# Will this change to a Trainium2 kernel pass its check?

The kernel runs 3 model parts in a row (unet, mamba780, pythia1b) on the 8 cores of one Trainium2 chip. It is written with Tile and Bass and kept as a source tree under src/, which a build step joins into one file. The check builds it, runs it in the instruction-level simulator with the race detector on, and compares the outputs with a reference. The source before the change passes.

## The change

~~~diff
--- a/src/mamba/output.py
+++ b/src/mamba/output.py
@@ -35,7 +35,7 @@
     mm.then_inc(k.sem("mo.pe24"), 1)
     a.wait_ge(k.sem("mo.pe24"), 1)
     a.copy(s["p24"][:], bank[0:96, :]).then_inc(k.sem("mo.p24"), 1)
-    here, sent = k.sem("mg.r24"), k.sem("mg.l")
+    here, sent = k.sem("mg.r24"), k.sem("agl0")
     p.wait_ge(k.sem("mg.sq"), 1)
     to_all(k, s["ssg24"][:].unsqueeze(2), s["ssq"][128 - LAST : 128, 2:3], "R p i -> S p R i", here, sent)
     p.wait_ge(k.sem("mo.p24"), 1)
--- a/src/mamba/plan.py
+++ b/src/mamba/plan.py
@@ -11,7 +11,6 @@
 PLAN += pack("UG", 0, [("rx", (ROWS, 3, CH), BF), ("r24", (96, 2, CH), BF), ("link", (P, 384), BF), ("put2", (P, 2, 128), BF), ("pb", (P, 2, CH), BF),
                        ("ssg24", (LAST, 8), F32), ("ssr", (96, 8, 3), F32)])
 PLAN += pack("UG", 9216, [("yb", (P, 3, 512), BF)])
-PLAN += pack("UG", 15360, [("p24", (96, 512), BF)])
 PLAN += pack("MA", 7680, [("rb", (P, 3, CH), BF)])
 PLAN += pack("UA", 6400, [
     ("E", (P, 18, 128), BF), ("vald", (P, 3, MINE), BF), ("vald2", (P, 2, MINE), BF), ("S1", (P, MINE), BF), ("S2", (P, MINE), BF),
@@ -31,7 +30,7 @@
     ("f2", (P, 12), F32), ("f3", (P, 6), F32)])
 PLAN += pack("UG", 12288, [("pb2", (P, CH), BF)])
 PLAN += pack("MA", 16992, [("rxs", (96, 3, 512), BF)])
-PLAN += pack("MW", 23552, [("vald3", (P, MINE), BF), ("pgs", (32, 384), BF)])
+PLAN += pack("MW", 23552, [("vald3", (P, MINE), BF), ("pgs", (32, 384), BF), ("p24", (96, 512), BF)])
 FIRST = UNET_LOADS
 L_U, L_UX, L_KP, L_Z, L_ZX, L_O = range(FIRST, FIRST + 6)
 LOADS = FIRST + 6
--- a/src/mamba/rows.py
+++ b/src/mamba/rows.py
@@ -3,7 +3,7 @@
 from src.common.roots import by_pool
 from src.mamba.config import CH, EPS, INNER, ROWS
 BLOCKS = (2, 1, 0)
-WHO = "ddaaaaaaa"
+WHO = "daaaaaaaa"
 def residual(k):
     s, p = k.sb, k.pool
     p.wait_ge(k.sem("un.y"), 4)
--- a/src/mamba/ssd.py
+++ b/src/mamba/ssd.py
@@ -1,8 +1,8 @@
 from src.common.kernel import ALU, BF
 from src.mamba.config import HEAD, HEADS, MINE
-INSIDE, CARRIED_PE, CARRIED_DV = {2: 5, 1: 8, 0: 9}, {2: 6, 1: 10}, {2: 11, 1: 13}
-FIRST_DV = {2: 6, 1: 8, 0: 10}
-STATE_DV, STATE_PE, COPIED_DV = {2: 5, 1: 7}, {2: 4, 1: 7}, {2: 9, 1: 12}
+INSIDE, CARRIED_PE, CARRIED_DV = {2: 5, 1: 9, 0: 10}, {2: 6, 1: 8}, {2: 6, 1: 9}
+FIRST_DV = {2: 4, 1: 11, 0: 13}
+STATE_DV, STATE_PE, COPIED_DV = {2: 3, 1: 7}, {2: 4, 1: 7}, {2: 5, 1: 8}
 def heads(ap):
     return ap.rearrange("p (h e) -> p h e", h=HEADS)
 def over(col, c, n):
@@ -18,9 +18,10 @@
     a.copy(s["link"][:], bank[:, 0:384]).then_inc(k.sem("ms.ac"), 1)
     v.wait_ge(k.sem("ms.ac"), 1)
     v.wait_ge(k.sem("mf.ac"), 18)
-    for c in (2, 1, 0):
-        e = s["E"][:, 6 * c : 6 * c + 6]
-        v.tensor_tensor(e, e, s["link"][:, 128 * c : 128 * c + 128].unsqueeze(1).to_broadcast([128, HEADS, 128]), ALU.mult).then_inc(k.sem("ms.dv"), 1)
+    linked(k, 2)
+def linked(k, c):
+    e = k.sb["E"][:, 6 * c : 6 * c + 6]
+    k.dve.tensor_tensor(e, e, k.sb["link"][:, 128 * c : 128 * c + 128].unsqueeze(1).to_broadcast([128, HEADS, 128]), ALU.mult).then_inc(k.sem("ms.dv"), 1)
 def turn(k):
     s, pe, sp = k.sb, k.pe, k.sem("ms.pe")
     b4, b5, eye = k.ps[4][:].bitcast(BF), k.ps[5][:].bitcast(BF), s["eye_bf"]
@@ -47,11 +48,11 @@
     v.tensor_tensor(heads(s["vald2"][:, 1]), turned(k, 1), over(s["f2"], 1, HEAD), ALU.mult).then_inc(dv, 1)
     v.wait_ge(k.sem("ms.ac"), 2)
     v.tensor_tensor(heads(s["vald"][:, 2]), turned(k, 2), over(s["dt"], 2, HEAD), ALU.mult).then_inc(dv, 1)
+def values1(k):
+    k.dve.tensor_tensor(heads(k.sb["vald2"][:, 0]), turned(k, 0), over(k.sb["f2"], 0, HEAD), ALU.mult).then_inc(k.sem("ms.dv"), 1)
 def late_values(k, c):
-    s, v, dv = k.sb, k.dve, k.sem("ms.dv")
-    if c == 1:
-        v.tensor_tensor(heads(s["vald2"][:, 0]), turned(k, 0), over(s["f2"], 0, HEAD), ALU.mult).then_inc(dv, 1)
-    v.tensor_tensor(heads(s["vald"][:, c]), turned(k, c), over(s["dt"], c, HEAD), ALU.mult).then_inc(dv, 1)
+    linked(k, c)
+    k.dve.tensor_tensor(heads(k.sb["vald"][:, c]), turned(k, c), over(k.sb["dt"], c, HEAD), ALU.mult).then_inc(k.sem("ms.dv"), 1)
 def state(k, n, bank):
     s, pe = k.sb, k.pe
     pe.wait_ge(k.sem("ms.dv"), STATE_DV[n])
--- a/src/schedule.py
+++ b/src/schedule.py
@@ -100,64 +100,64 @@
     for x in (1, 2, 3):
         m_conv.taps(k, x)
         m_conv.activate(k, x)
+    proj.gate(k, b[6], 2, "mf.ac", 12)
     k.pe.wait_ge(k.sem("mf.ac"), 16)
     ssd.link(k, b[7])
+    gate.silu(k, 2, b[6])
     ssd.turn(k)
     ssd.values(k)
-    proj.gate(k, b[6], 2, "mf.ac", 12)
-    gate.silu(k, 2, b[6])
-    ssd.late_values(k, 1)
     ssd.state(k, 2, b[0])
     ssd.state_copy(k, 2, b[0])
     ssd.inside(k, 2, b[1])
-    ssd.late_values(k, 0)
     ssd.carried_pe(k, 2, b[2])
     ssd.carried_dve(k, 2, b[2])
-    ssd.state(k, 1, b[3])
-    ssd.inside(k, 1, b[5])
-    ssd.inside(k, 0, b[4])
     gate.gate(k, 2, b[1])
-    ssd.state_copy(k, 1, b[3])
-    rows.spread(k, 0, b[2], (k.sem("ms.dv"), 11))
+    ssd.values1(k)
     gate.turn(k, 2, b[6])
     m_output.partial24(k, b[7])
+    ssd.state(k, 1, b[3])
+    ssd.state_copy(k, 1, b[3])
+    k.pe.wait_ge(k.sem("mg.dv"), 1)
+    m_output.residual_rows(k, b[1], b[2])
     ssd.carried_pe(k, 1, b[0])
-    k.pe.wait_ge(k.sem("mg.dv"), 1)
-    k.pe.wait_ge(k.sem("mr.rx"), 1)
-    m_output.residual_rows(k, b[1], b[2])
-    proj.gate(k, b[3], 1, "ms.dv", 12)
+    ssd.carried_dve(k, 1, b[0])
+    ssd.late_values(k, 1)
+    proj.gate(k, b[3], 1, "ms.dv", 8)
     gate.silu(k, 1, b[3])
-    ssd.carried_dve(k, 1, b[0])
+    ssd.inside(k, 1, b[5])
+    ssd.late_values(k, 0)
     gate.gate(k, 1, b[5])
     m_output.residual_turn(k, b[2])
     proj.gate(k, b[6], 0, "mg.t", 2)
     gate.silu(k, 0, b[6])
+    ssd.inside(k, 0, b[4])
     gate.turn(k, 1, b[3])
     gate.gate(k, 0, b[4])
-    rows.spread(k, 1, b[7], (k.sem("mo.p24"), 1))
-    rows.spread(k, 2, b[1], (k.sem("mo.x"), 3))
-    rows.partial_pe(k, 0, b[0], (k.sem("ms.dv"), 13))
+    rows.partial_pe(k, 0, b[0], (k.sem("ms.dv"), 9))
     rows.copy(k, 0, b[0])
     gate.turn(k, 0, b[6])
+    rows.spread(k, 0, b[7], (k.sem("mo.p24"), 1))
+    rows.spread(k, 1, b[1], (k.sem("mo.x"), 3))
     load_table(k, SQRT)
     rows.squares_send(k)
-    rows.partial_pe(k, 1, b[7], (k.sem("mr.rx"), 2))
-    rows.copy(k, 1, b[7])
     p_prep.gains(k)
 def pythia_layer(k, y1):
     b = k.ps
     k.sp.wait_ge(k.sem("mj.pe"), 10)
     k.sp.wait_ge(k.sem("mg.r24"), 64)
+    k.sp.wait_ge(*sent(k, 6))
     stream.issue(k, pythia.L_PO, pythia.out(k) + pythia.down(k, 0) + pythia.down(k, 1))
     k.pe.wait_ge(k.sem("mg.t"), 4)
     m_output.sum24(k, b[6])
+    rows.partial_pe(k, 1, b[7], (k.sem("mr.rx"), 1))
+    rows.copy(k, 1, b[7])
     rows.partial_pe(k, 2, b[2], (k.sem("mo.x"), 4))
     rows.copy(k, 2, b[2])
     rows.partial_pe(k, 3, b[5], (k.sem("mg.dv"), 2))
     rows.copy(k, 3, b[5])
     rows.partial_send(k, 0)
     p_norm.mean(k, b[6][:, 312:336])
-    rows.partial_pe(k, 4, b[1], (k.sem("mr.rx"), 3))
+    rows.partial_pe(k, 4, b[1], (k.sem("mr.rx"), 2))
     rows.copy(k, 4, b[1])
     rows.squares_scale(k)
     p_norm.variance(k, b[6][:, 336:360])
@@ -182,6 +182,7 @@
     p_qkv.finish(k, b[4][:, 0:96], b[6][:, 0:48], b[0])
     p_attention.scores(k, b[3], b[1])
     p_attention.softmax(k, b[1])
+    rows.spread(k, 2, b[5], rows.copied(k, 3))
     ffn.up(k, b[0], range(0, 4))
     k.pe.wait_ge(k.sem("pq.dv"), 3)
     p_attention.turn(k, b[3], b[4])
@@ -204,9 +205,9 @@
     p_output.rows(k, b[0])
     rows.stored(k, 2)
     k.pool.wait_ge(k.sem("po.y"), 16)
-    for n in (3, 4):
+    for n in (3, 6):
         k.pool.wait_ge(*sent(k, n))
-    k.pool.wait_ge(k.sem("mg.l"), 16 * 12)
+    k.pool.wait_ge(k.sem("mg.l"), 16 * 8)
     k.pool.wait_ge(k.sem("mr.l"), 16 * 3)
     sends_done(k, 4)
 def store(k, out, dram):
~~~

## Review

The diff moves tile p24 in src/mamba/plan.py from the pack at UG 15360 into the pack at MW 23552 and changes the ms.dv wait tables in src/mamba/ssd.py. Starting from that plan hunk: at which offsets do the packs of the MW and UG regions lie, and which tiles share the bytes that p24 takes after vald3 and pgs?

~~~text
$ cat -n src/mamba/plan.py | sed -n '1,60p'
1	from concourse import bass
2	from src.common.arena import pack
3	from src.common.kernel import BF, F32, P
4	from src.mamba.config import CH, CHUNKS, EXTRA, HEADS, INNER, LAST, MINE, ROWS, SHARE, STATE
5	from src.unet.plan import LOADS as UNET_LOADS
6	KC = CHUNKS + EXTRA
7	PLAN = pack("CONST", 4096, [("tri", (P, 128), F32), ("ones_f", (P, 128), F32), ("mask4", (P, 512), BF), ("mask_f", (P, 512), F32)])
8	PLAN += pack("MW", 0, [("wu", (P, KC, MINE), BF), ("wz", (P, KC, MINE), BF), ("wpg", (P, KC, 2 * SHARE), BF), ("wpi", (P, CHUNKS, 2 * SHARE), BF), ("wdt", (P, KC, HEADS), BF)])
9	PLAN += pack("CONST", 1632, [("tri_bf", (P, 128), BF), ("dah", (P, 18), BF), ("dal", (P, 18), BF), ("gT24", (P, 3, 32), BF)])
10	PLAN += pack("MO", 0, [("wor", (P, 3, CH), BF)])
11	PLAN += pack("UG", 0, [("rx", (ROWS, 3, CH), BF), ("r24", (96, 2, CH), BF), ("link", (P, 384), BF), ("put2", (P, 2, 128), BF), ("pb", (P, 2, CH), BF),
12	                       ("ssg24", (LAST, 8), F32), ("ssr", (96, 8, 3), F32)])
13	PLAN += pack("UG", 9216, [("yb", (P, 3, 512), BF)])
14	PLAN += pack("UG", 15360, [("p24", (96, 512), BF)])
15	PLAN += pack("MA", 7680, [("rb", (P, 3, CH), BF)])
16	PLAN += pack("UA", 6400, [
17	    ("E", (P, 18, 128), BF), ("vald", (P, 3, MINE), BF), ("vald2", (P, 2, MINE), BF), ("S1", (P, MINE), BF), ("S2", (P, MINE), BF),
18	    ("ysum", (P, 2, MINE), F32)])
19	PLAN += pack("UA", 19456, [("wcol", (P, 10), BF), ("pick", (P, 112), BF)])
20	PLAN += pack("UA", 2560, [("xrow", (LAST, CH), BF), ("xres", (P, 12, LAST), BF)])
21	PLAN += pack("MA", 0, [("sq", (P, CHUNKS, 384), BF)])
22	PLAN += pack("MA", 0, [("pga", (32, 384), F32), ("pgm", (32, 384), F32)])
23	PLAN += pack("MA", 0, [("sz", (P, 3, MINE), BF), ("mg", (P, 3, MINE), BF), ("gT", (P, 3, 384), BF), ("sqj", (P, MINE), BF)])
24	PLAN += pack("MA", 7680, [("Rb", (P, 384), F32), ("uS", (P, 4, 392), BF), ("valT", (P, 3, 384), BF), ("putT", (P, 384), BF), ("getT", (P, 384), BF)])
25	PLAN += pack("MA", 16992, [
26	    ("dg", (P, 12, 128), BF), ("dpg", (P, 4, 32), BF), ("dskip", (P, 3, 128), BF),
27	    ("mvrow", (17, 128), BF), ("trow", (4, 512), BF), ("tpg", (4, 2 * SHARE), BF), ("brow3", (1, 18), BF), ("gcol", (P, 17), F32), ("tapc", (P, 16), F32), ("b18", (P, 18), F32), ("skc", (P, 3), F32), ("rst", (P, 3), F32),
28	    ("dx", (P, 18), F32), ("dl", (P, 18), F32), ("dt", (P, 18), F32), ("da", (P, 18), F32), ("na", (P, 6), F32), ("nrl", (P, 18), F32),
29	    ("tot", (P, 18), F32), ("er", (P, 18), F32), ("de", (P, 18), F32), ("et", (P, 18), F32), ("ssq", (P, 3), F32),
30	    ("rs", (96, 3), F32), ("rs24", (24, 1), F32), ("pickx", (P, 112), F32),
31	    ("f2", (P, 12), F32), ("f3", (P, 6), F32)])
32	PLAN += pack("UG", 12288, [("pb2", (P, CH), BF)])
33	PLAN += pack("MA", 16992, [("rxs", (96, 3, 512), BF)])
34	PLAN += pack("MW", 23552, [("vald3", (P, MINE), BF), ("pgs", (32, 384), BF)])
35	FIRST = UNET_LOADS
36	L_U, L_UX, L_KP, L_Z, L_ZX, L_O = range(FIRST, FIRST + 6)
37	LOADS = FIRST + 6
38	def _rows(dst, src):
39	    by = src.rearrange("(r q) n -> r q n", q=160)
40	    return [(dst[:, 0:8], src.rearrange("(r q) n -> q r n", q=160)[0:128])] + [(dst[:, 8 + h], by[:, 128 + h : 160 : 2]) for h in range(2)]
41	def _extra(dst, src):
42	    last = src[1408:1440].rearrange("(c h) n -> c h n", h=2)
43	    return [(dst[:, 10], src[1280:1408]), (dst[0:96, 11], src[1440:1536]), (dst[0:16, 12:14], last)]
44	def loads(k):
45	    mine = k.ins["mamba780_w_u"][:, bass.ds(k.rank(k.sp) * MINE, MINE)]
46	    return [[_rows(dst, src[0:1280]), _extra(dst, src)] for dst, src in ((k.sb["wu"], mine), (k.sb["wz"], k.ins["mamba780_w_z"]))]
47	def shared(k, eng, x):
48	    return [x[:, bass.ds(k.rank(eng) * SHARE + at, SHARE)] for at in (INNER, INNER + STATE)]
49	def shared_loads(k):
50	    out = []
51	    for b, src in enumerate(shared(k, k.pool, k.ins["mamba780_w_u"])):
52	        dst = k.sb["wpg"][:, :, SHARE * b : SHARE * b + SHARE]
53	        out += _rows(dst, src[0:1280]) + _extra(dst, src)
54	    return out
55	def dt_loads(k):
56	    dst, src = k.sb["wdt"], k.ins["mamba780_w_dt"]
57	    return _rows(dst, src[0:1280]) + _extra(dst, src)
58	def output_loads(k):
59	    by = k.ins["mamba780_w_o"].rearrange("(m p) n -> p m n", p=128)
60	    return [[(k.sb["wor"][:, m], by[:, m]) for m in range(3)]]
~~~

From src/mamba/plan.py line 34: p24 now follows vald3 and pgs in the MW pack at 23552, which lies above the pack of wu, wz, wpg, wpi and wdt starting at 0. Open hazards: p24 overlap in MW, the put2/rx and yb/pb2 neighbours in UG, ms.dv counts, mr.rx counts, agl0 increments, and bank 7 and 5 reuse. Which other packs are placed in MW or UG?

~~~text
$ grep -rnE '"(MW|UG)"|^(MINE|CH|SHARE|CHUNKS|EXTRA|HEADS|HEAD|LAST|ROWS|INNER|STATE)\b.*=|def pack|agl0|"agl|def sent\b|def sends_done|def copied|def stored' src
src/mamba/config.py:2:HEADS, HEAD = 6, 64
src/mamba/config.py:3:MINE = HEADS * HEAD
src/mamba/config.py:4:LAST = 24
src/mamba/config.py:5:ROWS = 16
src/mamba/config.py:6:CHUNKS = 10
src/mamba/config.py:7:EXTRA = 4
src/mamba/config.py:9:SHARE = STATE // 8
src/mamba/rows.py:37:def copied(k, x):
src/mamba/rows.py:77:def stored(k, j):
src/mamba/plan.py:8:PLAN += pack("MW", 0, [("wu", (P, KC, MINE), BF), ("wz", (P, KC, MINE), BF), ("wpg", (P, KC, 2 * SHARE), BF), ("wpi", (P, CHUNKS, 2 * SHARE), BF), ("wdt", (P, KC, HEADS), BF)])
src/mamba/plan.py:11:PLAN += pack("UG", 0, [("rx", (ROWS, 3, CH), BF), ("r24", (96, 2, CH), BF), ("link", (P, 384), BF), ("put2", (P, 2, 128), BF), ("pb", (P, 2, CH), BF),
src/mamba/plan.py:13:PLAN += pack("UG", 9216, [("yb", (P, 3, 512), BF)])
src/mamba/plan.py:14:PLAN += pack("UG", 15360, [("p24", (96, 512), BF)])
src/mamba/plan.py:32:PLAN += pack("UG", 12288, [("pb2", (P, CH), BF)])
src/mamba/plan.py:34:PLAN += pack("MW", 23552, [("vald3", (P, MINE), BF), ("pgs", (32, 384), BF)])
src/pythia/config.py:2:CHUNKS = CH // 128
src/pythia/config.py:13:ROWS = (("g_a", 16), ("b_a", 16), ("g_m", 16), ("b_m", 16), ("b_q", 2), ("b_k", 2), ("b_up", 8), ("b_o", 2), ("b_down", 2), ("b_v", 2))
src/pythia/plan.py:9:PLAN += [("wdown", (P, UP, 2048), BF, "MW", 0), ("pwo", (P, 2, 2048), BF, "MW", 32768)]
src/common/arena.py:10:def pack(region, byte, tensors):
src/common/exchange.py:10:def sent(k, n):
src/common/exchange.py:11:    return k.sem(f"agl{n % 2}"), PIECES * (n // 2 + 1)
src/common/exchange.py:15:    local = k.sem(f"agl{n % 2}")
src/common/exchange.py:47:def sends_done(k, calls):
src/unet/config.py:2:MINE = CH // 8
src/unet/config.py:3:CHUNKS = 10
src/unet/plan.py:16:    ("gA", (P, CHUNKS, POS), BF, "UG", 0),
src/unet/plan.py:17:    ("gB", (P, CHUNKS, POS), BF, "UG", 10240),
src/unet/plan.py:53:    ("pt", (P, 2, 4, 512), BF, "UG", 0),
~~~

The result shows wdown (src/pythia/plan.py line 9) placed at MW 0, so p24 may lie under an incoming weight load, and sent(k, n) returns agl of n modulo 2 and PIECES times (n // 2 + 1). The diff puts the p24 sends on agl0. What is PIECES, which increments reach agl0 there, and what does sent(k, 6) require?

~~~text
$ cat -n src/common/exchange.py | sed -n '1,60p'
1	from concourse.replica_groups import get_cc_xor_peer_info
2	from src.common.kernel import CORES
3	PIECES = 64
4	def to_all(k, dst, src, pattern, arrived, local, **sizes):
5	    return k.pool.remote_dma_broadcast_einops(dst, src, remote_sem=arrived, local_sem=local, repeat=pattern, sizes=sizes or None)
6	def deal(k, dst, src, pattern, arrived, local):
7	    return k.pool.remote_dma_broadcast_einops(dst, src, remote_sem=arrived, local_sem=local, rearrange=pattern)
8	def arrival(k, n, piece):
9	    return k.sem(f"ag{n % 2}{piece}")
10	def sent(k, n):
11	    return k.sem(f"agl{n % 2}"), PIECES * (n // 2 + 1)
12	def gather160(k, n, buf, wide, fold, cut, sem, value):
13	    width = wide.shape[1]
14	    js = width // 128
15	    local = k.sem(f"agl{n % 2}")
16	    def straight(piece, a, b):
17	        to_all(k, buf[:, 0:8, a:b], wide[:, a:b], "R p t -> S p R t", arrival(k, n, piece), local)
18	    k.pool.wait_ge(sem, value - 1)
19	    straight("A", 0, cut)
20	    k.pool.wait_ge(sem, value)
21	    for h in range(2):
22	        to_all(k, buf[:, 8 + h, 0:width], fold[h : 32 * js : 2, :], "R (j c) t -> S (R c) (j t)", arrival(k, n, "F"), local, j=js)
23	    straight("B", cut, width)
24	def engines(rank):
25	    mask = get_cc_xor_peer_info(rank, rank).peer_dma_mask
26	    return [e for e in range(16) if mask >> e & 1]
27	GAIN = sum(len(engines(r)) for r in range(1, CORES))
28	def to_rank0(k, moves, sem):
29	    for arm in k.pool.switch_core_id(n=128):
30	        r = arm.logical % CORES
31	        if r == 0:
32	            k.pool.nop()
33	            continue
34	        peer = get_cc_xor_peer_info(arm.logical, r)
35	        assert peer.peer_dma_mask == sum(1 << e for e in engines(r))
36	        todo = moves(r)
37	        for i, (dst, src) in enumerate(todo):
38	            mask = sum(1 << e for e in engines(r)[i :: len(todo)])
39	            k.pool.remote_dma(dst, src, k.sem(sem), k.sem("p2p"), peer.peer_pid, peer.peer_routing_id, mask)
40	def on_rank0_wait(k, sem, value, ready):
41	    for arm in k.pool.switch_core_id(n=128):
42	        if arm.logical % CORES == 0:
43	            k.pool.wait_ge(k.sem(sem), value)
44	        else:
45	            k.pool.nop()
46	    k.pool.nop().then_inc(k.sem(ready), 1)
47	def sends_done(k, calls):
48	    for arm in k.pool.switch_core_id(n=128):
49	        r = arm.logical % CORES
50	        if r:
51	            k.pool.wait_ge(k.sem("p2p"), calls * len(engines(r)))
52	        else:
53	            k.pool.nop()
~~~

From the diff hunk in src/mamba/output.py: the local semaphore of the p24 and ssg24 sends changes from mg.l to agl0. Which accesses write and read p24, how many pieces do the sends make, and which banks and waits do partial24, sum24 and residual_rows use?

~~~text
$ cat -n src/mamba/output.py | sed -n '1,80p'
1	from src.common.exchange import to_all
2	from src.common.kernel import ALU, AXIS, BF
3	from src.common.roots import by_act
4	from src.common.stream import loaded
5	from src.common.turn import columns, turn
6	from src.mamba.config import EPS, INNER, LAST
7	from src.mamba.plan import L_O
8	def residual_rows(k, bank_a, bank_b):
9	    s, a = k.sb, k.act
10	    wide, fold, x = bank_a[:].bitcast(BF), bank_b[:].bitcast(BF), s["xrow"]
11	    rows = columns(wide[0:LAST], 8) + columns(fold[0:LAST], 2)
12	    turn(k, [(dst, s["yT"][:, ch, 384 - LAST : 384]) for ch, dst in enumerate(rows)]).then_inc(k.sem("mo.xp"), 1)
13	    by = x[:, 0:1280].rearrange("p (r q) -> p r q", q=160)
14	    a.wait_ge(k.sem("mo.xp"), 1)
15	    a.copy(by[:, :, 0:128], wide[0:LAST, 0:1024].rearrange("p (r q) -> p r q", q=128))
16	    for h in range(2):
17	        a.copy(by[:, :, 128 + h : 160 : 2], fold[0:LAST, 128 * h : 128 * h + 128].rearrange("p (r c) -> p r c", r=8)).then_inc(k.sem("mo.x"), 1)
18	    a.wait_ge(k.sem("mo.x"), 2)
19	    a.copy(x[:, 1280:1536], x[:, 0:256]).then_inc(k.sem("mo.x"), 1)
20	def residual_turn(k, bank):
21	    s, pe, a, x = k.sb, k.pe, k.act, k.sb["xrow"]
22	    turned = bank[:].bitcast(BF)[:, 0 : 12 * LAST]
23	    pe.wait_ge(k.sem("mo.x"), 3)
24	    turn(k, zip(columns(turned, 12, LAST), columns(x[:], 12))).then_inc(k.sem("mo.xp"), 1)
25	    a.wait_ge(k.sem("mo.xp"), 2)
26	    a.copy(s["xres"][:].rearrange("p c t -> p (c t)"), turned).then_inc(k.sem("mo.x"), 1)
27	def partial24(k, bank):
28	    s, pe, a, p = k.sb, k.pe, k.act, k.pool
29	    pe.wait_ge(*loaded(k, L_O))
30	    pe.wait_ge(k.sem("mg.t"), 1)
31	    for m in range(3):
32	        for n in range(3):
33	            mm = pe.matmul(bank[32 * n : 32 * n + 32, :], s["gT24"][:, m], s["wor"][:, m, 512 * n : 512 * n + 512], start=(m == 0), stop=(m == 2),
34	                           tile_position=(0, 32 * n))
35	    mm.then_inc(k.sem("mo.pe24"), 1)
36	    a.wait_ge(k.sem("mo.pe24"), 1)
37	    a.copy(s["p24"][:], bank[0:96, :]).then_inc(k.sem("mo.p24"), 1)
38	    here, sent = k.sem("mg.r24"), k.sem("mg.l")
39	    p.wait_ge(k.sem("mg.sq"), 1)
40	    to_all(k, s["ssg24"][:].unsqueeze(2), s["ssq"][128 - LAST : 128, 2:3], "R p i -> S p R i", here, sent)
41	    p.wait_ge(k.sem("mo.p24"), 1)
42	    for n in range(3):
43	        to_all(k, s["r24"][:, :, 512 * n : 512 * n + 512], s["p24"][32 * n : 32 * n + LAST, :], "R (h a) c -> S (R a) h c", here, sent, h=2)
44	def sum24(k, bank):
45	    s, pe, v, dv = k.sb, k.pe, k.dve, k.sem("mo.dv24")
46	    bank_s = bank[:, 12 * LAST : 13 * LAST]
47	    pe.wait_ge(k.sem("mg.r24"), 64)
48	    for ch in range(12):
49	        for h in range(2):
50	            mm = pe.matmul(bank[:, LAST * ch : LAST * ch + LAST], s["r24"][:, h, 128 * ch : 128 * ch + 128], s["pick"][0:96, 32 + 24 * h : 56 + 24 * h],
51	                           start=(h == 0), stop=(h == 1))
52	    mm.then_inc(k.sem("mo.pe24"), 1)
53	    v.wait_ge(k.sem("mg.r24"), 64)
54	    v.tensor_reduce(s["rs24"][:], s["ssg24"][:], AXIS.X, ALU.add).then_inc(dv, 1)
55	    v.wait_ge(dv, 1)
56	    v.tensor_scalar(s["dgs"][:], s["eye"][0:LAST, 0:LAST], s["rs24"][:], None, ALU.mult).then_inc(dv, 1)
57	    pe.wait_ge(dv, 2)
58	    pe.matmul(bank_s, s["ones_f"][0:LAST, :], s["dgs"][:]).then_inc(k.sem("mo.pe24"), 1)
59	    v.wait_ge(k.sem("mo.pe24"), 3)
60	    v.tensor_scalar(s["rsb"][:], bank_s, 1.0 / INNER, EPS, ALU.mult, ALU.add).then_inc(dv, 1)
61	    by_act(k, s["rsb"][:], dv, 3, k.sem("mo.rs"), 1)
62	    v.wait_ge(dv, 4)
63	    y = bank[:, 0 : 12 * LAST].rearrange("p (c t) -> p c t", t=LAST)
64	    v.tensor_tensor(s["xf"][:], y, s["rsb"][:].unsqueeze(1).to_broadcast([128, 12, LAST]), ALU.mult).then_inc(dv, 1)
65	    v.wait_ge(dv, 5)
66	    v.wait_ge(k.sem("mo.x"), 4)
67	    v.tensor_tensor(s["xT"][:, 0:12], s["xf"][:], s["xres"][:], ALU.add).then_inc(dv, 1)
~~~

PIECES is 64, so sent(k, 6) asks agl0 for 256; gather160 makes four sends on agl of n modulo 2, and partial24 (src/mamba/output.py lines 40 and 43) makes four sends. Which gather numbers are called, who waits on sent, and where else are p24, ssg24, mg.l and mg.r24 used?

~~~text
$ grep -rnE 'gather160|sent\(|agl|mg\.l|mg\.r24|p24|ssg24|to_all|vald3|"pgs"|MW|wdown|mr\.rx|mr\.l|ms\.dv' src
src/mamba/output.py:1:from src.common.exchange import to_all
src/mamba/output.py:37:    a.copy(s["p24"][:], bank[0:96, :]).then_inc(k.sem("mo.p24"), 1)
src/mamba/output.py:38:    here, sent = k.sem("mg.r24"), k.sem("mg.l")
src/mamba/output.py:40:    to_all(k, s["ssg24"][:].unsqueeze(2), s["ssq"][128 - LAST : 128, 2:3], "R p i -> S p R i", here, sent)
src/mamba/output.py:41:    p.wait_ge(k.sem("mo.p24"), 1)
src/mamba/output.py:43:        to_all(k, s["r24"][:, :, 512 * n : 512 * n + 512], s["p24"][32 * n : 32 * n + LAST, :], "R (h a) c -> S (R a) h c", here, sent, h=2)
src/mamba/output.py:47:    pe.wait_ge(k.sem("mg.r24"), 64)
src/mamba/output.py:53:    v.wait_ge(k.sem("mg.r24"), 64)
src/mamba/output.py:54:    v.tensor_reduce(s["rs24"][:], s["ssg24"][:], AXIS.X, ALU.add).then_inc(dv, 1)
src/mamba/rows.py:10:    deal(k, s["rx"][:, :, 0:1280], s["xt"][:, 0:3], "R (S a) i c -> S a i (R c)", k.sem("mr.x"), k.sem("mg.l"))
src/mamba/rows.py:22:    k.act.copy(s["rxs"][:, i], bank[0:96, :]).then_inc(k.sem("mr.rx"), 1)
src/mamba/rows.py:28:        deal(k, k.sb["ssr"][32 * n : 32 * n + ROWS], k.sb["ssq"][:], "R (S a) i -> S a R i", k.sem("mr.s"), k.sem("mg.l"))
src/mamba/rows.py:57:    deal(k, k.sb["rb"][:, BLOCKS[j]], src, "R (S a) c -> S (R a) c", k.sem(f"mr.r{j}"), k.sem("mr.l"))
src/mamba/rows.py:65:    for wait in ((k.sem("mr.fin"), j + 1), (k.sem("mr.pool"), 1), (k.sem("mr.rx"), 3)):
src/mamba/gate.py:14:        v.wait_ge(k.sem("ms.dv"), CARRIED_DV[c])
src/mamba/plan.py:8:PLAN += pack("MW", 0, [("wu", (P, KC, MINE), BF), ("wz", (P, KC, MINE), BF), ("wpg", (P, KC, 2 * SHARE), BF), ("wpi", (P, CHUNKS, 2 * SHARE), BF), ("wdt", (P, KC, HEADS), BF)])
src/mamba/plan.py:12:                       ("ssg24", (LAST, 8), F32), ("ssr", (96, 8, 3), F32)])
src/mamba/plan.py:14:PLAN += pack("UG", 15360, [("p24", (96, 512), BF)])
src/mamba/plan.py:34:PLAN += pack("MW", 23552, [("vald3", (P, MINE), BF), ("pgs", (32, 384), BF)])
src/mamba/conv.py:1:from src.common.exchange import to_all
src/mamba/conv.py:47:    v.tensor_tensor(s["pgs"][:], x, m, ALU.mult).then_inc(dv, 1)
src/mamba/conv.py:50:        to_all(k, s[name][:], s["pgs"][b : 2 * SHARE : 2, :], "R c t -> S (R c) t", k.sem("mq.in"), k.sem("mg.l"))
src/mamba/ssd.py:23:        v.tensor_tensor(e, e, s["link"][:, 128 * c : 128 * c + 128].unsqueeze(1).to_broadcast([128, HEADS, 128]), ALU.mult).then_inc(k.sem("ms.dv"), 1)
src/mamba/ssd.py:42:    s, v, a, sp, dv = k.sb, k.dve, k.act, k.sem("ms.pe"), k.sem("ms.dv")
src/mamba/ssd.py:46:    v.tensor_tensor(heads(s["vald3"][:]), turned(k, 0), over(s["f3"], 0, HEAD), ALU.mult).then_inc(dv, 1)
src/mamba/ssd.py:51:    s, v, dv = k.sb, k.dve, k.sem("ms.dv")
src/mamba/ssd.py:57:    pe.wait_ge(k.sem("ms.dv"), STATE_DV[n])
src/mamba/ssd.py:59:    terms = ((0, s["vald3"][:]), (1, s["vald2"][:, 1])) if n == 2 else ((0, s["vald2"][:, 0]),)
src/mamba/ssd.py:65:    k.dve.tensor_copy(k.sb[f"S{n}"][:], bank[:, 0:MINE]).then_inc(k.sem("ms.dv"), 1)
src/mamba/ssd.py:68:    pe.wait_ge(k.sem("ms.dv"), FIRST_DV[c])
src/mamba/ssd.py:76:    k.pe.wait_ge(k.sem("ms.dv"), COPIED_DV[c])
src/mamba/ssd.py:80:    k.dve.tensor_tensor(heads(k.sb["ysum"][:, c - 1]), heads(bank[:, 0:MINE]), over(k.sb["er"], c, HEAD), ALU.mult).then_inc(k.sem("ms.dv"), 1)
src/pythia/output.py:1:from src.common.exchange import deal, to_all
src/pythia/output.py:26:            mm = pe.matmul(bank[:, TOK * o : TOK * o + TOK], s["wdown"][:, j, 128 * o : 128 * o + 128], s["hid"][:, j], start=False,
src/pythia/output.py:34:    deal(k, s["rv"][:], s["po"][:].rearrange("p c t -> p (c t)"), "R p (S f) -> S p R f", k.sem("po.r"), k.sem("mg.l"))
src/pythia/output.py:49:    to_all(k, s["y2row"][:], s["y2s"][:], "R p c -> S p (R c)", k.sem("po.y"), k.sem("mg.l"))
src/pythia/plan.py:9:PLAN += [("wdown", (P, UP, 2048), BF, "MW", 0), ("pwo", (P, 2, 2048), BF, "MW", 32768)]
src/pythia/plan.py:37:    return [_thirds(k.sb["wdown"], _rows(k.ins["pythia1b_w_down"]), cuts)]
src/schedule.py:13:        eng.wait_ge(*sent(k, n))
src/schedule.py:121:    rows.spread(k, 0, b[2], (k.sem("ms.dv"), 11))
(64 lines in all)
~~~

The next lines follow from the ssd.py hunk, whose tables INSIDE, CARRIED_PE, CARRIED_DV, FIRST_DV, STATE_DV and COPIED_DV are rewritten. In what order does the old code increment ms.dv, and which instruction waits by each table?

~~~text
$ cat -n src/mamba/ssd.py | sed -n '1,80p'
1	from src.common.kernel import ALU, BF
2	from src.mamba.config import HEAD, HEADS, MINE
3	INSIDE, CARRIED_PE, CARRIED_DV = {2: 5, 1: 8, 0: 9}, {2: 6, 1: 10}, {2: 11, 1: 13}
4	FIRST_DV = {2: 6, 1: 8, 0: 10}
5	STATE_DV, STATE_PE, COPIED_DV = {2: 5, 1: 7}, {2: 4, 1: 7}, {2: 9, 1: 12}
6	def heads(ap):
7	    return ap.rearrange("p (h e) -> p h e", h=HEADS)
8	def over(col, c, n):
9	    return col[:, HEADS * c : HEADS * c + HEADS].unsqueeze(2).to_broadcast([128, HEADS, n])
10	def link(k, bank):
11	    s, pe, a, v = k.sb, k.pe, k.act, k.dve
12	    pe.wait_ge(k.sem("mq.in"), 32)
13	    for c in range(3):
14	        t = slice(128 * c, 128 * c + 128)
15	        mm = pe.matmul(bank[:, t], s["putT"][:, t], s["getT"][:, t])
16	    mm.then_inc(k.sem("ms.pe"), 1)
17	    a.wait_ge(k.sem("ms.pe"), 1)
18	    a.copy(s["link"][:], bank[:, 0:384]).then_inc(k.sem("ms.ac"), 1)
19	    v.wait_ge(k.sem("ms.ac"), 1)
20	    v.wait_ge(k.sem("mf.ac"), 18)
21	    for c in (2, 1, 0):
22	        e = s["E"][:, 6 * c : 6 * c + 6]
23	        v.tensor_tensor(e, e, s["link"][:, 128 * c : 128 * c + 128].unsqueeze(1).to_broadcast([128, HEADS, 128]), ALU.mult).then_inc(k.sem("ms.dv"), 1)
24	def turn(k):
25	    s, pe, sp = k.sb, k.pe, k.sem("ms.pe")
26	    b4, b5, eye = k.ps[4][:].bitcast(BF), k.ps[5][:].bitcast(BF), s["eye_bf"]
27	    pe.wait_ge(k.sem("mc.ac"), 7)
28	    pe.wait_ge(k.sem("mq.in"), 32)
29	    for c in range(3):
30	        for m in range(3):
31	            dst = (b4[:, 512 * c : 512 * c + 384] if c < 2 else b5[:, 0:384])[:, 128 * m : 128 * m + 128]
32	            mm = pe.transpose(dst, s["valT"][:, m, 128 * c : 128 * c + 128], eye[:])
33	        if c == 1:
34	            mm.then_inc(sp, 1)
35	    for c in range(2):
36	        mm = pe.transpose(b5[:, 512 + 128 * c : 640 + 128 * c], s["putT"][:, 128 * c : 128 * c + 128], eye[:])
37	    mm.then_inc(sp, 1)
38	def turned(k, c):
39	    b4, b5 = k.ps[4][:].bitcast(BF), k.ps[5][:].bitcast(BF)
40	    return heads(b4[:, 512 * c : 512 * c + 384] if c < 2 else b5[:, 0:384])
41	def values(k):
42	    s, v, a, sp, dv = k.sb, k.dve, k.act, k.sem("ms.pe"), k.sem("ms.dv")
43	    a.wait_ge(sp, 3)
44	    a.copy(s["put2"][:].rearrange("p c n -> p (c n)"), k.ps[5][:].bitcast(BF)[:, 512:768]).then_inc(k.sem("ms.ac"), 1)
45	    v.wait_ge(sp, 2)
46	    v.tensor_tensor(heads(s["vald3"][:]), turned(k, 0), over(s["f3"], 0, HEAD), ALU.mult).then_inc(dv, 1)
47	    v.tensor_tensor(heads(s["vald2"][:, 1]), turned(k, 1), over(s["f2"], 1, HEAD), ALU.mult).then_inc(dv, 1)
48	    v.wait_ge(k.sem("ms.ac"), 2)
49	    v.tensor_tensor(heads(s["vald"][:, 2]), turned(k, 2), over(s["dt"], 2, HEAD), ALU.mult).then_inc(dv, 1)
50	def late_values(k, c):
51	    s, v, dv = k.sb, k.dve, k.sem("ms.dv")
52	    if c == 1:
53	        v.tensor_tensor(heads(s["vald2"][:, 0]), turned(k, 0), over(s["f2"], 0, HEAD), ALU.mult).then_inc(dv, 1)
54	    v.tensor_tensor(heads(s["vald"][:, c]), turned(k, c), over(s["dt"], c, HEAD), ALU.mult).then_inc(dv, 1)
55	def state(k, n, bank):
56	    s, pe = k.sb, k.pe
57	    pe.wait_ge(k.sem("ms.dv"), STATE_DV[n])
58	    pe.wait_ge(k.sem("ms.ac"), 2)
59	    terms = ((0, s["vald3"][:]), (1, s["vald2"][:, 1])) if n == 2 else ((0, s["vald2"][:, 0]),)
60	    for c, val in terms:
61	        mm = pe.matmul(bank[:, 0:MINE], s["put2"][:, c], val, start=(c == 0), stop=(c == n - 1))
62	    mm.then_inc(k.sem("ms.pe"), 1)
63	def state_copy(k, n, bank):
64	    k.dve.wait_ge(k.sem("ms.pe"), STATE_PE[n])
65	    k.dve.tensor_copy(k.sb[f"S{n}"][:], bank[:, 0:MINE]).then_inc(k.sem("ms.dv"), 1)
66	def inside(k, c, bank):
67	    s, pe = k.sb, k.pe
68	    pe.wait_ge(k.sem("ms.dv"), FIRST_DV[c])
69	    for m in range(3):
70	        pe.matmul(bank[:, 128 * m : 128 * m + 128], s["valT"][:, m, 128 * c : 128 * c + 128], s["dskip"][:, m], start=(m == 0), stop=False, skip_group_check=True)
71	    for h in range(HEADS):
72	        mm = pe.matmul(bank[:, HEAD * h : HEAD * h + HEAD], s["E"][:, 6 * c + h], s["vald"][:, c, HEAD * h : HEAD * h + HEAD],
73	                       start=False, stop=(h == HEADS - 1), skip_group_check=True)
74	    mm.then_inc(k.sem("ms.pe"), 1)
75	def carried_pe(k, c, bank):
76	    k.pe.wait_ge(k.sem("ms.dv"), COPIED_DV[c])
77	    k.pe.matmul(bank[:, 0:MINE], k.sb["getT"][:, 128 * c : 128 * c + 128], k.sb[f"S{c}"][:]).then_inc(k.sem("ms.pe"), 1)
78	def carried_dve(k, c, bank):
79	    k.dve.wait_ge(k.sem("ms.pe"), CARRIED_PE[c])
80	    k.dve.tensor_tensor(heads(k.sb["ysum"][:, c - 1]), heads(bank[:, 0:MINE]), over(k.sb["er"], c, HEAD), ALU.mult).then_inc(k.sem("ms.dv"), 1)
~~~

The counts of the new order work out from ssd.py and the diff: ms.dv is link 1, values 2 to 4, copies and carries 5, 6, 8, 9, values1 7, late values 10 to 13; ms.pe is inside 5, 9, 10 and carried 6, 8. The agl0 list was cut off. Which lines gather, wait on sent, or wait on mg.l, mr.rx and mo.p24?

~~~text
$ grep -rnE 'gather160\(|sent\(|agl|"mg\.l"\), |"mr\.(rx|fin|pool)"|mo\.p24|rows\.(spread|copied|partial|copy|stored|residual|squares)|stream\.issue|gather\(|free\(' src/schedule.py
13:        eng.wait_ge(*sent(k, n))
14:def after_gather(k, n, *engs):
19:    stream.issue(k, unet.L_C1, unet.taps(k, 1, TAPS[:2]))
23:    rows.squares_begin(k)
27:    after_gather(k, 0, k.act)
31:    after_gather(k, 0, k.sp)
32:    stream.issue(k, unet.L_C2, unet.taps(k, 2, TAPS) + q[:1])
35:    stream.issue(k, unet.L_K, key[:1] + q[1:] + key[1:])
36:    stream.issue_by(k.act, k.sem("w.v"), unet.value(k))
37:    stream.issue_by(k.act, k.sem("w.o"), unet.out(k))
41:    stream.issue_by(k.pool, k.sem("w.qkv"), pythia.attention(k, "q"))
43:    after_gather(k, 2, k.sp)
45:    stream.issue(k, mamba.L_U, first + pythia.early(k) + later + mamba.output_loads(k))
46:    after_gather(k, 2, k.pool)
47:    stream.issue_by(k.pool, k.sem("w.dt"), mamba.dt_loads(k))
48:    stream.issue_by(k.pool, k.sem("w.dt"), mamba.shared_loads(k))
63:    after_gather(k, 4, k.sp)
64:    stream.issue(k, pythia.L_VP, pythia.values(k) + pythia.up(k, 0) + pythia.up(k, 1))
96:    rows.residual(k)
98:    stream.issue_by(k.pool, k.sem("w.qkv"), pythia.attention(k, "kv"))
121:    rows.spread(k, 0, b[2], (k.sem("ms.dv"), 11))
126:    k.pe.wait_ge(k.sem("mr.rx"), 1)
137:    rows.spread(k, 1, b[7], (k.sem("mo.p24"), 1))
138:    rows.spread(k, 2, b[1], (k.sem("mo.x"), 3))
139:    rows.partial_pe(k, 0, b[0], (k.sem("ms.dv"), 13))
140:    rows.copy(k, 0, b[0])
143:    rows.squares_send(k)
144:    rows.partial_pe(k, 1, b[7], (k.sem("mr.rx"), 2))
145:    rows.copy(k, 1, b[7])
151:    stream.issue(k, pythia.L_PO, pythia.out(k) + pythia.down(k, 0) + pythia.down(k, 1))
154:    rows.partial_pe(k, 2, b[2], (k.sem("mo.x"), 4))
155:    rows.copy(k, 2, b[2])
156:    rows.partial_pe(k, 3, b[5], (k.sem("mg.dv"), 2))
157:    rows.copy(k, 3, b[5])
158:    rows.partial_send(k, 0)
160:    rows.partial_pe(k, 4, b[1], (k.sem("mr.rx"), 3))
161:    rows.copy(k, 4, b[1])
162:    rows.squares_scale(k)
165:    rows.partial_pe(k, 5, b[3], (k.sem("mg.t"), 3))
166:    rows.copy(k, 5, b[3])
(55 lines in all)
~~~

The ssd.py lines closed the ms.dv and ms.pe tables. The schedule hunk moves rows.spread calls and the diff changes WHO to one d and eight a. In src/mamba/rows.py, which engine does each copy, what do spread, copied and partial_pe wait for, and does any fixed number depend on WHO?

~~~text
$ cat -n src/mamba/rows.py | sed -n '1,80p'
1	from src.common.exchange import GAIN, deal, on_rank0_wait, to_rank0
2	from src.common.kernel import ALU, AXIS
3	from src.common.roots import by_pool
4	from src.mamba.config import CH, EPS, INNER, ROWS
5	BLOCKS = (2, 1, 0)
6	WHO = "ddaaaaaaa"
7	def residual(k):
8	    s, p = k.sb, k.pool
9	    p.wait_ge(k.sem("un.y"), 4)
10	    deal(k, s["rx"][:, :, 0:1280], s["xt"][:, 0:3], "R (S a) i c -> S a i (R c)", k.sem("mr.x"), k.sem("mg.l"))
11	def repeat(k):
12	    k.pool.wait_ge(k.sem("mr.x"), 16)
13	    k.pool.tensor_copy(k.sb["rx"][:, :, 1280:CH], k.sb["rx"][:, :, 0:256]).then_inc(k.sem("mr.dup"), 1)
14	def spread(k, j, bank, *waits):
15	    s, i = k.sb, BLOCKS[j]
16	    for wait in ((k.sem("mr.dup"), 1), *waits):
17	        k.pe.wait_ge(*wait)
18	    for n in range(3):
19	        mm = k.pe.matmul(bank[32 * n : 32 * n + 32, :], s["eye_bf"][0:ROWS, 0:32], s["rx"][:, i, 512 * n : 512 * n + 512], tile_position=(0, 32 * n))
20	    mm.then_inc(k.sem("mr.sp"), 1)
21	    k.act.wait_ge(k.sem("mr.sp"), j + 1)
22	    k.act.copy(s["rxs"][:, i], bank[0:96, :]).then_inc(k.sem("mr.rx"), 1)
23	def squares_begin(k):
24	    k.pool.memset(k.sb["ssr"][:], 1.0)
25	def squares_send(k):
26	    k.pool.wait_ge(k.sem("mg.sq"), 3)
27	    for n in range(3):
28	        deal(k, k.sb["ssr"][32 * n : 32 * n + ROWS], k.sb["ssq"][:], "R (S a) i -> S a R i", k.sem("mr.s"), k.sem("mg.l"))
29	def squares_scale(k):
30	    v, dv, rs = k.dve, k.sem("mr.dv"), k.sb["rs"][:]
31	    v.wait_ge(k.sem("mr.s"), 48)
32	    v.tensor_reduce(rs, k.sb["ssr"][:].rearrange("p r i -> p i r"), AXIS.X, ALU.add).then_inc(dv, 1)
33	    v.wait_ge(dv, 1)
34	    v.tensor_scalar(rs, rs, 1.0 / INNER, EPS, ALU.mult, ALU.add).then_inc(dv, 1)
35	    k.pool.wait_ge(dv, 2)
36	    by_pool(k, rs).then_inc(k.sem("mr.pool"), 1)
37	def copied(k, x):
38	    return k.sem(f"mr.e{WHO[x]}"), WHO[: x + 1].count(WHO[x])
39	def partial_pe(k, x, bank, *waits):
40	    s, pe, i, n = k.sb, k.pe, BLOCKS[x // 3], x % 3
41	    for wait in ((k.sem("mg.t"), 2 + x // 3), *waits):
42	        pe.wait_ge(*wait)
43	    for m in range(3):
44	        mm = pe.matmul(bank[:], s["gT"][:, m, 128 * i : 128 * i + 128], s["wor"][:, m, 512 * n : 512 * n + 512], start=(m == 0), stop=(m == 2))
45	    mm.then_inc(k.sem("mr.pe"), 1)
46	def copy(k, x, bank):
47	    j, n = x // 3, x % 3
48	    eng = {"a": k.act, "d": k.dve}[WHO[x]]
49	    dst = (k.sb["pb"][:, j] if j < 2 else k.sb["pb2"][:])[:, 512 * n : 512 * n + 512]
50	    eng.wait_ge(k.sem("mr.pe"), x + 1)
51	    (eng.copy if WHO[x] == "a" else eng.tensor_copy)(dst, bank[:]).then_inc(copied(k, x)[0], 1)
52	def partial_send(k, j):
53	    k.pool.wait_ge(k.sem("mr.s"), 48)
54	    for x in range(3 * j, 3 * j + 3):
55	        k.pool.wait_ge(*copied(k, x))
56	    src = k.sb["pb"][:, j] if j < 2 else k.sb["pb2"][:]
57	    deal(k, k.sb["rb"][:, BLOCKS[j]], src, "R (S a) c -> S (R a) c", k.sem(f"mr.r{j}"), k.sem("mr.l"))
58	def finish(k, j, bank, *waits):
59	    s, pe, v, i = k.sb, k.pe, k.dve, BLOCKS[j]
60	    for wait in ((k.sem(f"mr.r{j}"), 16), *waits):
61	        pe.wait_ge(*wait)
62	    for n in range(3):
63	        mm = pe.matmul(bank[32 * n : 32 * n + 32, :], s["pick"][:, 0:32], s["rb"][:, i, 512 * n : 512 * n + 512], tile_position=(0, 32 * n))
64	    mm.then_inc(k.sem("mr.fin"), 1)
65	    for wait in ((k.sem("mr.fin"), j + 1), (k.sem("mr.pool"), 1), (k.sem("mr.rx"), 3)):
66	        v.wait_ge(*wait)
67	    v.scalar_tensor_tensor(s["yb"][0:96, i], bank[0:96, :], s["rs"][:, i : i + 1], s["rxs"][:, i], ALU.mult, ALU.add).then_inc(k.sem("mr.y"), 1)
68	def send(k, dram, j):
69	    out = dram.rearrange("(s a) c -> s a c", s=8)
70	    def moves(r):
71	        return [(out[r, :, 512 * n : 512 * n + 512], k.sb["yb"][32 * n : 32 * n + ROWS, BLOCKS[j]]) for n in range(3)]
72	    k.pool.wait_ge(k.sem("mr.y"), j + 1)
73	    k.act.wait_ge(k.sem("mr.y"), j + 1)
74	    for dst, src in moves(0):
75	        k.act.dma_start(out=dst, in_=src).then_inc(k.sem(f"mo.own{j}"), 16)
76	    to_rank0(k, moves, f"mo.rows{j}")
77	def stored(k, j):
78	    k.pool.wait_ge(k.sem(f"mo.own{j}"), 48)
79	    on_rank0_wait(k, f"mo.rows{j}", GAIN, f"y1.{j}")
~~~

The ssd.py lines and src/schedule.py line 121 show spread 0 waiting on ms.dv 11 before the change. The hunk of the layer order around src/schedule.py line 100 must be worked against its surroundings. What runs before it, and where are the sent waits placed?

~~~text
$ cat -n src/schedule.py | sed -n '1,79p'
1	from concourse import mybir
2	from src.common import arena, stream
3	from src.common.exchange import GAIN, arrival, on_rank0_wait, sends_done, sent
4	from src.common.kernel import BF
5	from src.common.warm import warm
6	from src.common.tables import EXP, GELU, SILU, SQRT, load_table
7	from src.mamba import conv as m_conv, decay, gate, norm, output as m_output, plan as mamba, prep, proj, rows, ssd
8	from src.pythia import attention as p_attention, ffn, norm as p_norm, output as p_output, plan as pythia, prep as p_prep, qkv as p_qkv
9	from src.unet import attention, conv, load, output, plan as unet
10	from src.unet.config import TAPS
11	def after_sends(k, n, *engs):
12	    for eng in engs:
13	        eng.wait_ge(*sent(k, n))
14	def after_gather(k, n, *engs):
15	    for eng in engs:
16	        eng.wait_ge(arrival(k, n, "B"), 16 * (n // 2 + 1))
17	def unet_layer(k):
18	    load.dmas(k)
19	    stream.issue(k, unet.L_C1, unet.taps(k, 1, TAPS[:2]))
20	    q, key = unet.query_key(k, "q"), unet.query_key(k, "k")
21	    load.turn(k)
22	    prep.columns_begin(k)
23	    rows.squares_begin(k)
24	    prep.masks(k)
25	    conv.block1(k)
26	    load.late_dmas(k)
27	    after_gather(k, 0, k.act)
28	    prep.dmas(k)
29	    warm(k, 27, k.ps[7])
30	    conv.convolve1(k)
31	    after_gather(k, 0, k.sp)
32	    stream.issue(k, unet.L_C2, unet.taps(k, 2, TAPS) + q[:1])
33	    conv.block2(k)
34	    after_sends(k, 1, k.sp, k.act)
35	    stream.issue(k, unet.L_K, key[:1] + q[1:] + key[1:])
36	    stream.issue_by(k.act, k.sem("w.v"), unet.value(k))
37	    stream.issue_by(k.act, k.sem("w.o"), unet.out(k))
38	    warm(k, 25, k.ps[0])
39	    conv.convolve2(k)
40	    after_sends(k, 1, k.pool)
41	    stream.issue_by(k.pool, k.sem("w.qkv"), pythia.attention(k, "q"))
42	    conv.block3(k)
43	    after_gather(k, 2, k.sp)
44	    first, later = mamba.loads(k)
45	    stream.issue(k, mamba.L_U, first + pythia.early(k) + later + mamba.output_loads(k))
46	    after_gather(k, 2, k.pool)
47	    stream.issue_by(k.pool, k.sem("w.dt"), mamba.dt_loads(k))
48	    stream.issue_by(k.pool, k.sem("w.dt"), mamba.shared_loads(k))
49	    prep.columns(k, k.ps[7])
50	    prep.diagonals(k)
51	    warm(k, 24, k.ps[5])
52	    attention.run(k, p_prep.dmas)
53	    conv.send(k, 3, "gB")
54	    k.pe.wait_ge(k.sem("un.h"), 8)
55	    p_prep.keys(k, range(0, 3), (k.ps[4], k.ps[5]), k.ps[7])
56	    prep.gains(k)
57	    warm(k, 3, k.ps[7])
58	    output.project(k)
59	    prep.late_gains(k)
60	    p_prep.columns(k, k.ps[6])
61	    p_prep.keys(k, range(3, 6), (k.ps[0], k.ps[1]), k.ps[7])
62	def mamba_stream(k, y0):
63	    after_gather(k, 4, k.sp)
64	    stream.issue(k, pythia.L_VP, pythia.values(k) + pythia.up(k, 0) + pythia.up(k, 1))
65	    output.own_rows(k, y0)
66	def mamba_layer(k, y0):
67	    b = k.ps
68	    k.pe.wait_ge(k.sem("pk.ac"), 6)
69	    norm.squares(k)
70	    output.turn_rows(k, b[5])
71	    def aside(k):
72	        proj.dt(k, b[0])
73	        proj.group(k, b[1])
74	        norm.sums(k, b[7])
75	    proj.first(k, b[3], aside)
76	    decay.steps(k, b[0])
77	    norm.spread(k, b[6])
78	    m_conv.pad(k)
79	    m_conv.scale(k, 0)
~~~

rows.py lines 37 to 51 derive counts from WHO and line 65 makes finish wait on mr.rx 3. Finish on DVE may stand ahead of the moved spread 2. In src/schedule.py from line 146: where do finish, the uses of b5 and the sent waits stand relative to ffn.up in front of which spread 2 is put?

~~~text
$ cat -n src/schedule.py | sed -n '146,214p'
146	    p_prep.gains(k)
147	def pythia_layer(k, y1):
148	    b = k.ps
149	    k.sp.wait_ge(k.sem("mj.pe"), 10)
150	    k.sp.wait_ge(k.sem("mg.r24"), 64)
151	    stream.issue(k, pythia.L_PO, pythia.out(k) + pythia.down(k, 0) + pythia.down(k, 1))
152	    k.pe.wait_ge(k.sem("mg.t"), 4)
153	    m_output.sum24(k, b[6])
154	    rows.partial_pe(k, 2, b[2], (k.sem("mo.x"), 4))
155	    rows.copy(k, 2, b[2])
156	    rows.partial_pe(k, 3, b[5], (k.sem("mg.dv"), 2))
157	    rows.copy(k, 3, b[5])
158	    rows.partial_send(k, 0)
159	    p_norm.mean(k, b[6][:, 312:336])
160	    rows.partial_pe(k, 4, b[1], (k.sem("mr.rx"), 3))
161	    rows.copy(k, 4, b[1])
162	    rows.squares_scale(k)
163	    p_norm.variance(k, b[6][:, 336:360])
164	    load_table(k, EXP)
165	    rows.partial_pe(k, 5, b[3], (k.sem("mg.t"), 3))
166	    rows.copy(k, 5, b[3])
167	    rows.partial_send(k, 1)
168	    rows.partial_pe(k, 6, b[7], rows.copied(k, 1))
169	    rows.copy(k, 6, b[7])
170	    rows.partial_pe(k, 7, b[0], rows.copied(k, 0))
171	    rows.copy(k, 7, b[0])
172	    p_norm.affine(k, 0, "ha")
173	    p_norm.affine(k, 1, "hm")
174	    p_output.begin(k)
175	    for i, out in enumerate((b[4][:, 0:48], b[4][:, 48:96], b[6][:, 0:48])):
176	        p_qkv.project(k, i, out)
177	    rows.partial_pe(k, 8, b[2], rows.copied(k, 2))
178	    rows.copy(k, 8, b[2])
179	    rows.partial_send(k, 2)
180	    on_rank0_wait(k, "un.rows", GAIN, "y0.ok")
181	    k.pe.wait_ge(*rows.copied(k, 7))
182	    p_qkv.finish(k, b[4][:, 0:96], b[6][:, 0:48], b[0])
183	    p_attention.scores(k, b[3], b[1])
184	    p_attention.softmax(k, b[1])
185	    ffn.up(k, b[0], range(0, 4))
186	    k.pe.wait_ge(k.sem("pq.dv"), 3)
187	    p_attention.turn(k, b[3], b[4])
188	    p_attention.mix(k, b[6])
189	    ffn.up(k, b[0], range(4, 8))
190	    load_table(k, GELU)
191	    ffn.gelu(k, b[0])
192	    for j, bank in ((0, b[2]), (1, b[7])):
193	        rows.finish(k, j, bank, rows.copied(k, 8))
194	        rows.send(k, y1[j], j)
195	    p_output.partial(k, b[1])
196	    p_output.send(k, b[1])
197	def last_rows(k, y1):
198	    b = k.ps
199	    rows.finish(k, 2, b[5])
200	    rows.send(k, y1[2], 2)
201	    p_output.reduce_dve(k)
202	    rows.stored(k, 0)
203	    rows.stored(k, 1)
204	    p_output.rows(k, b[0])
205	    rows.stored(k, 2)
206	    k.pool.wait_ge(k.sem("po.y"), 16)
207	    for n in (3, 4):
208	        k.pool.wait_ge(*sent(k, n))
209	    k.pool.wait_ge(k.sem("mg.l"), 16 * 12)
210	    k.pool.wait_ge(k.sem("mr.l"), 16 * 3)
211	    sends_done(k, 4)
212	def store(k, out, dram):
213	    with k.tc.If(k.rank(k.sp) == 0):
214	        k.nc.sync.dma_start(out=out, in_=dram)
~~~

The schedule lines above show after_sends wrapping sent. The waits on agl0 decide whether the p24 increments there can meet a wait meant for gather 4; the count on mg.l is a separate matter. Which lines wait on these, and who calls gather160 with which number?

~~~text
$ grep -rnE 'after_sends|sent\(|gather160\(|agl|mg\.l"|\.send\(k, [0-9]|mj\.pe|def send|mr\.e|ms\.pe"|"mg\.(dv|t|sq|ac)"' src
src/mamba/proj.py:9:        (bank, lambda ch, at=at: w[:, ch, at : at + 128], lambda ch, a, b: y[:, ch, a:b], k.sem("mj.pe")) for at in (0,)], (1, aside))
src/mamba/proj.py:16:        whole(k, bank[:, 6 * i : 6 * i + 6], lambda ch: y[:, ch, 128 * i : 128 * i + 128], lambda ch: w[:, ch], k.sem("mj.pe"))
src/mamba/proj.py:23:    mm.then_inc(k.sem("mj.pe"), 1)
src/mamba/proj.py:25:    whole(k, bank[:, 0:384], lambda ch: k.sb["wu"][:, ch, at : at + 128], lambda ch: k.sb["yT"][:, ch], k.sem("mj.pe"))
src/mamba/proj.py:30:    whole(k, bank[:, 0:MINE], lambda ch: y[:, ch, 128 * i : 128 * i + 128], lambda ch: w[:, ch], k.sem("mj.pe"))
src/mamba/output.py:30:    pe.wait_ge(k.sem("mg.t"), 1)
src/mamba/output.py:38:    here, sent = k.sem("mg.r24"), k.sem("mg.l")
src/mamba/output.py:39:    p.wait_ge(k.sem("mg.sq"), 1)
src/mamba/decay.py:8:    v.wait_ge(k.sem("mj.pe"), 3)
src/mamba/rows.py:10:    deal(k, s["rx"][:, :, 0:1280], s["xt"][:, 0:3], "R (S a) i c -> S a i (R c)", k.sem("mr.x"), k.sem("mg.l"))
src/mamba/rows.py:26:    k.pool.wait_ge(k.sem("mg.sq"), 3)
src/mamba/rows.py:28:        deal(k, k.sb["ssr"][32 * n : 32 * n + ROWS], k.sb["ssq"][:], "R (S a) i -> S a R i", k.sem("mr.s"), k.sem("mg.l"))
src/mamba/rows.py:38:    return k.sem(f"mr.e{WHO[x]}"), WHO[: x + 1].count(WHO[x])
src/mamba/rows.py:41:    for wait in ((k.sem("mg.t"), 2 + x // 3), *waits):
src/mamba/rows.py:68:def send(k, dram, j):
src/mamba/gate.py:6:    k.act.wait_ge(k.sem("mj.pe"), 10 - c)
src/mamba/gate.py:7:    k.act.activation(k.sb["sz"][:, c], bank[:, 0:MINE], ACT.Silu, scale=k.sb["rst"][:, c : c + 1]).then_inc(k.sem("mg.ac"), 1)
src/mamba/gate.py:10:    v.wait_ge(k.sem("ms.pe"), INSIDE[c])
src/mamba/gate.py:11:    v.wait_ge(k.sem("mg.ac"), 3 - c)
src/mamba/gate.py:15:        v.tensor_tensor(s["ysum"][:, c - 1], y, s["ysum"][:, c - 1], ALU.add).then_inc(k.sem("mg.dv"), 1)
src/mamba/gate.py:16:        v.wait_ge(k.sem("mg.dv"), 3 - c)
src/mamba/gate.py:21:        a.wait_ge(k.sem("mg.sq"), 2 - c)
src/mamba/gate.py:22:    a.activation(s["sqj"][:], s["mg"][:, c], ACT.Square, accum_out=s["ssq"][:, c : c + 1]).then_inc(k.sem("mg.sq"), 1)
src/mamba/gate.py:32:        v.tensor_tensor(s["gT24"][:, :, 0:24], src[:, :, 104:128], gain.to_broadcast([128, 3, 24]), ALU.mult).then_inc(k.sem("mg.t"), 1)
src/mamba/gate.py:33:    v.tensor_tensor(s["gT"][:, :, 128 * c : 128 * c + 128], src, gain.to_broadcast([128, 3, 128]), ALU.mult).then_inc(k.sem("mg.t"), 1)
src/mamba/conv.py:13:    v.wait_ge(k.sem("mj.pe"), READY[x])
src/mamba/conv.py:50:        to_all(k, s[name][:], s["pgs"][b : 2 * SHARE : 2, :], "R c t -> S (R c) t", k.sem("mq.in"), k.sem("mg.l"))
src/mamba/ssd.py:16:    mm.then_inc(k.sem("ms.pe"), 1)
src/mamba/ssd.py:17:    a.wait_ge(k.sem("ms.pe"), 1)
src/mamba/ssd.py:25:    s, pe, sp = k.sb, k.pe, k.sem("ms.pe")
src/mamba/ssd.py:42:    s, v, a, sp, dv = k.sb, k.dve, k.act, k.sem("ms.pe"), k.sem("ms.dv")
src/mamba/ssd.py:62:    mm.then_inc(k.sem("ms.pe"), 1)
src/mamba/ssd.py:64:    k.dve.wait_ge(k.sem("ms.pe"), STATE_PE[n])
src/mamba/ssd.py:74:    mm.then_inc(k.sem("ms.pe"), 1)
src/mamba/ssd.py:77:    k.pe.matmul(bank[:, 0:MINE], k.sb["getT"][:, 128 * c : 128 * c + 128], k.sb[f"S{c}"][:]).then_inc(k.sem("ms.pe"), 1)
src/mamba/ssd.py:79:    k.dve.wait_ge(k.sem("ms.pe"), CARRIED_PE[c])
src/pythia/output.py:29:def send(k, bank):
src/pythia/output.py:34:    deal(k, s["rv"][:], s["po"][:].rearrange("p c t -> p (c t)"), "R p (S f) -> S p R f", k.sem("po.r"), k.sem("mg.l"))
src/pythia/output.py:49:    to_all(k, s["y2row"][:], s["y2s"][:], "R p c -> S p (R c)", k.sem("po.y"), k.sem("mg.l"))
src/schedule.py:11:def after_sends(k, n, *engs):
(63 lines in all)
~~~

CARRIED_DV is used at src/mamba/gate.py line 14. The schedule hunk also shifts gate.silu 2 and gate.turn. Which engines and counts do silu, gate and turn use, and do they read ysum, bank and ssq in the order that the new schedule gives?

~~~text
$ cat -n src/mamba/gate.py | sed -n '1,60p'
1	from src.common.kernel import ACT, ALU, BF
2	from src.common.turn import columns, turn as turn_blocks
3	from src.mamba.config import MINE
4	from src.mamba.ssd import CARRIED_DV, INSIDE
5	def silu(k, c, bank):
6	    k.act.wait_ge(k.sem("mj.pe"), 10 - c)
7	    k.act.activation(k.sb["sz"][:, c], bank[:, 0:MINE], ACT.Silu, scale=k.sb["rst"][:, c : c + 1]).then_inc(k.sem("mg.ac"), 1)
8	def gate(k, c, bank):
9	    s, v, a = k.sb, k.dve, k.act
10	    v.wait_ge(k.sem("ms.pe"), INSIDE[c])
11	    v.wait_ge(k.sem("mg.ac"), 3 - c)
12	    y = bank[:, 0:MINE]
13	    if c:
14	        v.wait_ge(k.sem("ms.dv"), CARRIED_DV[c])
15	        v.tensor_tensor(s["ysum"][:, c - 1], y, s["ysum"][:, c - 1], ALU.add).then_inc(k.sem("mg.dv"), 1)
16	        v.wait_ge(k.sem("mg.dv"), 3 - c)
17	        y = s["ysum"][:, c - 1]
18	    v.tensor_tensor(s["mg"][:, c], y, s["sz"][:, c], ALU.mult).then_inc(k.sem("mg.out"), 1)
19	    a.wait_ge(k.sem("mg.out"), 3 - c)
20	    if c < 2:
21	        a.wait_ge(k.sem("mg.sq"), 2 - c)
22	    a.activation(s["sqj"][:], s["mg"][:, c], ACT.Square, accum_out=s["ssq"][:, c : c + 1]).then_inc(k.sem("mg.sq"), 1)
23	def turn(k, c, bank):
24	    s, pe, v, n = k.sb, k.pe, k.dve, 3 - c
25	    b = bank[:].bitcast(BF)
26	    pe.wait_ge(k.sem("mg.out"), n)
27	    turn_blocks(k, zip(columns(b, 3), columns(s["mg"][:, c], 3))).then_inc(k.sem("mg.pe"), 1)
28	    v.wait_ge(k.sem("mg.pe"), n)
29	    src = b[:, 0:384].rearrange("p (m t) -> p m t", m=3)
30	    gain = s["gcol"][:, 14:17].unsqueeze(2)
31	    if c == 2:
32	        v.tensor_tensor(s["gT24"][:, :, 0:24], src[:, :, 104:128], gain.to_broadcast([128, 3, 24]), ALU.mult).then_inc(k.sem("mg.t"), 1)
33	    v.tensor_tensor(s["gT"][:, :, 128 * c : 128 * c + 128], src, gain.to_broadcast([128, 3, 128]), ALU.mult).then_inc(k.sem("mg.t"), 1)
~~~

gate.py lines 6 to 33 and schedule.py lines 147 to 211 showed the counts and bank uses; their order has no cycle. The sent and gather160 grep was cut off, so a wait for agl0 192 in unread lines, such as schedule.py lines 80 to 99, stays open, as does b6's guard mf.ac 12. Does the changed kernel pass?

## Verdict

1. The change delays linking tiles 1 and 0, reorders banks and spreads, moves p24 to MW and its sends to agl0.
2. In UG, rx takes 9216 bytes and r24 6144, so link starts at 15360, where old p24 lay. Link now lives longer; p24 moves behind pgs at MW 23552+768+768=25088.
3. wdown at MW 0 likely covers p24. SP now waits for sent(k, 6)=64*4=256; gathers 0, 2, 4 give 192 and partial24's four sends (one of ssq, three of p24) 64. mg.l falls from 12 to 8 sends.
4. ms.dv: vald3 2, vald2 3, vald 4, S2 5, carried 6, values1 7, S1 8, carried 9, late pairs 11 and 13. ms.pe: states 4, 7; inside 5, 9, 10; carried 6, 8. The tables match.
5. Banks: b0 waits ms.dv 9, b3 ms.dv 8, b7 mo.p24 then mr.rx 1, b1 mo.x 3 then mr.rx 2. Spread 2 in b5 follows copied 3; finish 2 likely follows its ACT copy through gelu. finish waits mr.rx 3 after spread 2, so no cycle.
6. copied derives its counts from WHO (rows.py 38).
7. Weightiest open risks: an unread wait for agl0 192 that p24 sends could meet, and b6 guarded by mf.ac 12 without the earlier 16. The second is likely harmless: four 128-column heads fill a bank.

Forecast: passes.

## The check

~~~text
tile_stack_unet_mamba780_pythia1b.py: 39 modules, 1948 lines
Relative error of output 0 in the simulator: 2.766e-03
Relative error of output 1 in the simulator: 4.561e-03
Relative error of output 2 in the simulator: 5.539e-03
1 passed
~~~

## What the pass rests on

The check passed, with relative errors up to 5.539e-03, and left open why. The new wait for sent(k, 6) in src/schedule.py stands ahead of the loads into wdown, placed at MW 0. Which bytes of wdown do down(k, 0) and down(k, 1) in src/pythia/plan.py write, and do they include 25088 to 26112, where p24 lies?

~~~text
$ cat -n src/pythia/plan.py | sed -n '1,60p'
1	from src.common.arena import pack
2	from src.common.kernel import BF, F32, P
3	from src.mamba.plan import L_KP, LOADS as MAMBA_LOADS
4	from src.pythia.config import CHUNKS, HEAD, NROWS, OWN, TOK, UP
5	PLAN = pack("PK", 0, [("kT", (P, 2, TOK, 128), BF), ("pwq", (P, CHUNKS, HEAD), BF), ("pwk", (P, CHUNKS, HEAD), BF), ("pwv", (P, CHUNKS, HEAD), BF),
6	                      ("vp", (P, TOK, HEAD), BF)])
7	PLAN += pack("MA", 0, [("kp", (P, TOK, HEAD), BF)])
8	PLAN += pack("UW", 0, [("wup", (P, CHUNKS, 128 * UP), BF)])
9	PLAN += [("wdown", (P, UP, 2048), BF, "MW", 0), ("pwo", (P, 2, 2048), BF, "MW", 32768)]
10	PLAN += pack("SPARE", 3584, [("prow", (NROWS, 128), BF), ("pcol", (P, NROWS), F32), ("rot", (64, 64), BF)])
11	PLAN += pack("UA", 1280, [("y2row", (TOK, 2048), BF)])
12	PLAN += pack("UA", 6400, [
13	    ("xT", (P, CHUNKS, TOK), BF), ("ha", (P, CHUNKS, TOK), BF), ("hm", (P, CHUNKS, TOK), BF), ("pgain", (P, 4, CHUNKS, TOK), BF), ("pt1", (P, CHUNKS, TOK), BF),
14	    ("xf", (P, OWN, TOK), F32), ("xsq", (P, OWN, TOK), BF), ("xh", (P, OWN, TOK), BF), ("rsb", (P, TOK), F32), ("lnm", (P, TOK), F32), ("lnr", (P, TOK), F32),
15	    ("dgs", (TOK, TOK), F32), ("qk", (P, 2, 2, TOK), BF), ("vT", (P, 2, TOK), F32), ("prod", (P, 2, TOK), F32), ("sS", (P, TOK), F32),
16	    ("pe1", (TOK, 130), BF), ("pT", (P, TOK), BF), ("dg2", (TOK, 2, TOK), F32), ("rp", (P, 2, TOK), F32), ("mixT", (P, 2, TOK), BF),
17	    ("upb", (P, UP, TOK), F32), ("hid", (P, UP, TOK), BF), ("eye8", (P, 128), BF)])
18	PLAN += pack("MA", 0, [("rv", (P, 8, 2 * TOK), F32), ("po", (P, CHUNKS, TOK), F32), ("ysl", (P, 2, TOK), F32),
19	                          ("y2s", (TOK, HEAD), BF), ("smx", (TOK, 4), F32)])
20	L_VP, L_UP0, L_UP1, L_PO, L_DN0, L_DN1 = range(MAMBA_LOADS, MAMBA_LOADS + 6)
21	def _thirds(dst, src, cuts):
22	    return [(dst[:, a:b], src[:, a:b]) for a, b in zip(cuts, cuts[1:])]
23	def _rows(x):
24	    return x.rearrange("(k p) n -> p k n", p=128)
25	def early(k):
26	    past = k.ins["pythia1b_k_past"].rearrange("b o s e -> s (b o) e")
27	    return [_thirds(k.sb["kp"], past, (0, 8, 16, 24))]
28	def attention(k, names):
29	    return [(k.sb[f"pw{x}"][:], _rows(k.ins[f"pythia1b_w_{x}"])) for x in names]
30	def values(k):
31	    return [_thirds(k.sb["vp"], k.ins["pythia1b_v_past"].rearrange("b o s e -> s (b o) e"), (0, 8, 16, 24))]
32	def up(k, half):
33	    cuts = (0, 3, 6, 8) if half == 0 else (8, 11, 14, 16)
34	    return [_thirds(k.sb["wup"], _rows(k.ins["pythia1b_w_up"]), cuts)]
35	def down(k, half):
36	    cuts = (0, 2, 3, 4) if half == 0 else (4, 6, 7, 8)
37	    return [_thirds(k.sb["wdown"], _rows(k.ins["pythia1b_w_down"]), cuts)]
38	def out(k):
39	    o, w = _rows(k.ins["pythia1b_w_o"]), k.sb["pwo"]
40	    return [[(w[:, 0], o[:, 0]), (w[:, 1, 0:1024], o[:, 1, 0:1024]), (w[:, 1, 1024:2048], o[:, 1, 1024:2048])]]
~~~

The check passed, yet the sent waits in unread lines were left open. Which lines of src/ use after_sends, sent or gather160, UP, or the agl names, so that the p24 counts on agl0 can be settled against each waiter?

~~~text
$ grep -rnE 'after_sends|sent\(k|gather160\(|"agl|^UP\b' src
src/mamba/output.py:38:    here, sent = k.sem("mg.r24"), k.sem("agl0")
src/pythia/config.py:4:UP = FF // 8 // 128
src/schedule.py:11:def after_sends(k, n, *engs):
src/schedule.py:13:        eng.wait_ge(*sent(k, n))
src/schedule.py:34:    after_sends(k, 1, k.sp, k.act)
src/schedule.py:40:    after_sends(k, 1, k.pool)
src/schedule.py:148:    k.sp.wait_ge(*sent(k, 6))
src/schedule.py:209:        k.pool.wait_ge(*sent(k, n))
src/common/exchange.py:10:def sent(k, n):
src/common/exchange.py:11:    return k.sem(f"agl{n % 2}"), PIECES * (n // 2 + 1)
src/common/exchange.py:12:def gather160(k, n, buf, wide, fold, cut, sem, value):
src/common/exchange.py:15:    local = k.sem(f"agl{n % 2}")
src/unet/output.py:15:    gather160(k, 4, s["yT"], s["x0"][:, 0:384], s["x1"], CUT, y, 2)
src/unet/conv.py:36:        a.wait_ge(*sent(k, n - 1))
src/unet/conv.py:42:    gather160(k, n, k.sb[buf], k.sb["h0"][:], k.sb["h1"], CUT, k.sem("un.h"), 2 * n + 2)
src/unet/attention.py:105:        v.wait_ge(*sent(k, 2))
~~~

The lines settle both questions: down(k, 1) writes rows 4 and 5, then 6, then 7, and row 6 of wdown starts at byte 6*4096=24576, so it covers p24 at 25088. The agl waiters are listed, none on agl0 192: the pool's end now waits for sent(k, 3) and sent(k, 6). Does removing the wait at src/schedule.py line 148 expose the p24 sends to this load?

SP's wait for sent(k, 6), agl0 at 256, guards the source bytes of the p24 sends. agl0 is the local semaphore of these sends, while mg.r24 counts what arrived at this core, not what the peers received from it. Without the wait, the load of wdown row 6, bytes 24576 to 28672 of MW, may write p24 at 25088 while a remote send still reads it.

~~~diff
--- a/src/schedule.py
+++ b/src/schedule.py
@@ -145,7 +145,6 @@
     b = k.ps
     k.sp.wait_ge(k.sem("mj.pe"), 10)
     k.sp.wait_ge(k.sem("mg.r24"), 64)
-    k.sp.wait_ge(*sent(k, 6))
     stream.issue(k, pythia.L_PO, pythia.out(k) + pythia.down(k, 0) + pythia.down(k, 1))
     k.pe.wait_ge(k.sem("mg.t"), 4)
     m_output.sum24(k, b[6])
~~~

The race detector should report a data race in MW between the SP load of wdown and the pool's remote send that reads p24; the build itself should succeed.

~~~text
tile_stack_unet_mamba780_pythia1b.py: 39 modules, 1947 lines
E   concourse.bass_interp.WorkerRaceCondition: Worker process crashed during simulation: 1 (exit code 1), 3 (exit code 1), 6 (exit code 1), 7 (exit code 1), 8 (exit code 1)
E   Worker 1 raised bass_rust.RaceCondition: Single-core race (core 0)
E   WRITE(timed_kernel/wdown_230) without proper synchronization with prior op READ(timed_kernel/p24_222) that updates agl0 to 224, but this WRITE only waited on agl0 >= 128. The prior op reads the source of core 0's remote-DMA group 24: 8 of 8 directions arrived; core 0 semaphore 195: arrival value 4, this WRITE is ordered after 64; core 1 semaphore 195: arrival value 28, this WRITE is ordered after 0; core 3 semaphore 195: arrival value 28, this WRITE is ordered after 0; core 4 semaphore 195: arrival value 28, this WRITE is ordered after 0; core 2 semaphore 195: arrival value 28, this WRITE is ordered after 0; core 5 semaphore 195: arrival value 34, this WRITE is ordered after 0; core 6 semaphore 195: arrival value 28, this WRITE is ordered after 0; core 7 semaphore 195: arrival value 30, this WRITE is ordered after 0 (semaphore values counted in increments since the start of the program). The current op is SDMA packets on HWDGE queue of SP (qSPDynamicHW) engines 0,1,2,3,4,5,6,7,8,9,10,11,12,13,14,15 (#64 on engine 0).
E   Prior Instruction I-2394 :  PL RemoteDMABroadcastHostgenTriggerAnt wait:S[mo_p24]>=1 out=[dt.bfloat16@timed_kernel/r24_160_set:[[3072, 96], [1536, 2], [1, 512]]] in=[dt.bfloat16@timed_kernel/p24_222_set:[[512, 24], [1, 512]]] contiguous_bytes=1024 remote_sem=195 remote_sem_name=mg_r24 local_sem_update=SyncUpdate(sync_type='semaphore', id=116, ant_name='agl0', update_mode='sem-add-imm', update_value=16, update_reg=None) src_stride_d=0 src_stride_i=3145728 src_stride_j=262144 dst_stride_s=3145728 dst_stride_i=3072 dst_stride_j=262144 dim_i=2 dim_j=12 dst_shared=False cce=0 cce_dtype=0 replica_group_size=8 port_peer_only=False  layer=timed_kernel
E   Current Instruction I-2559 :  SP DMACopy out=[dt.bfloat16@timed_kernel/wdown_230_set+12288:[[16384, 128], [1, 2048]]] in=[dt.bfloat16@pythia1b_w_down_set+1572864:[[2048, 128], [1, 2048]]] queue=qSPDynamicHW mode=Copy oob_is_err=True cce_op=AluOpType.bypass single_packet=False ant_dge_precooked=True  update:S[w4]+=16 layer=timed_kernel
E   Prior READ AP: PhysicalAccessPattern(ap=[[512, 12], [6144, 2], [1, 512]], offset=0, dtype=dt.bfloat16, dynamic_ap_info=None, memref='timed_kernel/p24_222', memsetref='timed_kernel/p24_222_set', shape_register=None, bass_ap=None)
E   Current WRITE AP: PhysicalAccessPattern(ap=[[16384, 128], [1, 2048]], offset=12288, dtype=dt.bfloat16, dynamic_ap_info=None, memref='timed_kernel/wdown_230', memsetref='timed_kernel/wdown_230_set', shape_register=None, bass_ap=None)
E   Shadow view of prior READ:1720
E   Shadow view of current WRITE:2531
E   Prior Instruction Traceback:
E     File "test_sim_stack_unet_mamba780_pythia1b.py", line 1161, in test_tile_stack_unet_mamba780_pythia1b
E       _rtest()
E     File "test_sim_stack_unet_mamba780_pythia1b.py", line 867, in test_tile_stack_unet_mamba780_pythia1b
E       _ret = tile_stack_unet_mamba780_pythia1b_kernel(tc, ins, outs)
E     File "src/main.py:9, in tile_stack_unet_mamba780_pythia1b_kernel
E       schedule__run(common_kernel__Kernel(tc, ins, outs))
E     File "src/schedule.py:226, in schedule__run
E       schedule__mamba_layer(k, y0)
E     File "src/schedule.py:117, in schedule__mamba_layer
E       mamba_output__partial24(k, b[7])
E     File "src/mamba/output.py:43, in mamba_output__partial24
E       common_exchange__to_all(k, s["r24"][:, :, 512 * n : 512 * n + 512], s["p24"][32 * n : 32 * n + mamba_config__LAST, :], "R (h a) c -> S (R a) h c", here, sent, h=2)
E     File "src/common/exchange.py:5, in common_exchange__to_all
E       return k.pool.remote_dma_broadcast_einops(dst, src, remote_sem=arrived, local_sem=local, repeat=pattern, sizes=sizes or None)
E     File "concourse/bass.py", line 830, in remote_dma_broadcast_einops
E   Current Instruction Traceback:
E     File "test_sim_stack_unet_mamba780_pythia1b.py", line 1161, in test_tile_stack_unet_mamba780_pythia1b
E       _rtest()
E     File "test_sim_stack_unet_mamba780_pythia1b.py", line 867, in test_tile_stack_unet_mamba780_pythia1b
E       _ret = tile_stack_unet_mamba780_pythia1b_kernel(tc, ins, outs)
E     File "src/main.py:9, in tile_stack_unet_mamba780_pythia1b_kernel
E       schedule__run(common_kernel__Kernel(tc, ins, outs))
E     File "src/schedule.py:227, in schedule__run
E       schedule__pythia_layer(k, y1)
E     File "src/schedule.py:148, in schedule__pythia_layer
E       common_stream__issue(k, pythia_plan__L_PO, pythia_plan__out(k) + pythia_plan__down(k, 0) + pythia_plan__down(k, 1))
E     File "src/common/stream.py:13, in common_stream__issue
E       k.sp.dma_start(out=dst, in_=src).then_inc(common_stream__ring(k, i), 16)
E   caused by RuntimeError: in instruction I-2559: OpDebugInfo(OpDebugInfoData { op_name: None, tensorizer_id: None, filename: Some("tile_stack_unet_mamba780_pythia1b.py"), lineno: Some(188), bass_funcname: Some("common_stream__issue"), kernel_name: Some("test_tile_stack_unet_mamba780_pythia1b:timed_kernel"), 
E   (The other workers' errors are in this exception's `raised`, and on stderr.)
1 failed
~~~

## Why

The change places p24 at MW 25088, inside row 6 of wdown (bytes 24576 to 28672), which SP loads in src/schedule.py. Gathers 0, 2 and 4 and partial24's four sends, three of which read p24, bring agl0 to 256, and SP awaits that through sent(k, 6). With this wait the check passed. Without it worker 1 raised RaceCondition: the write of wdown had waited only on agl0 >= 128, while the prior read of p24 updates agl0 to 224. The wait for mg.r24 was still there. The runs do not isolate the renumbered ms.dv and ms.pe waits or the bank order.

In these versions the p24 sends and the wdown load held with p24 outside MW, or with SP awaiting agl0 256, and raced where they shared bytes without that wait.

Read before the verdict: src/mamba/plan.py:1-60, src/common/exchange.py:1-60, src/mamba/output.py:1-80, src/mamba/ssd.py:1-80, src/mamba/rows.py:1-80, src/schedule.py:1-79, src/schedule.py:146-214, src/mamba/gate.py:1-60.
